# Will this change to a Trainium2 kernel pass its check?

The kernel runs 3 model parts in a row (vith, minicpm2, bitnet) on the 8 cores of one Trainium2 chip. It is written with Tile and Bass and kept as a source tree under src/, which a build step joins into one file. The check builds it, runs it in the instruction-level simulator with the race detector on, and compares the outputs with a reference. The source before the change passes.

## The change

~~~diff
--- a/src/schedule.py
+++ b/src/schedule.py
@@ -27,12 +27,12 @@
 def _vith(k, stream):
     k.stage = "v_qkv"
     weave(k, "v_qkv0", v_qkv.run(k, V0), (stream.beside(6), 0, 1))
-    weave(k, "v_qkv1", v_qkv.run(k, V1), (stream.beside(6), 0, 1))
+    weave(k, "v_qkv1", v_qkv.run(k, V1), (stream.beside(5), 0, 1))
     weave(k, "m_tables", m_tables.turn(k))
     weave(k, "b_tables", b_tables.build(k))
     k.stage = "v_attn"
     mixed = {}
-    weave(k, "v_attn", v_attention.run(k, mixed), (stream.beside(8, 2), 0, 1), (warm(k, banks.SUM, 10, 1), 0, 1), (by(3, v_oproj.run(k, V0, mixed=mixed)), 7, 1))
+    weave(k, "v_attn", v_attention.run(k, mixed), (stream.beside(10), 0, 1), (warm(k, banks.SUM, 10, 1), 0, 1), (by(3, v_oproj.run(k, V0, mixed=mixed)), 7, 1))
     v_oproj.share(k, V0)
     weave(k, "v_oproj1", v_oproj.run(k, V1, banks=banks.HIGH))
     v_oproj.share(k, V1)
@@ -42,11 +42,11 @@
     weave(k, "v_norm1", b_cache.turns(k, keys), (v_norms.second(k, V1), 2, 1), (m_mlp.clear(k), 7, 1))
     v_norms.share(k, V1)
     k.stage = "v_mlp"
-    weave(k, "v_up0", v_mlp.up(k, V0), (stream.beside(6), 0, 1))
-    weave(k, "v_down0", v_mlp.down(k, V0), (stream.beside(5), 0, 1))
+    weave(k, "v_up0", v_mlp.up(k, V0), (stream.beside(3), 0, 1))
+    weave(k, "v_down0", v_mlp.down(k, V0))
     v_oproj.share(k, V0)
     weave(k, "v_up1", v_mlp.up(k, V1, banks=banks.HIGH[:2]))
-    weave(k, "v_down1", v_mlp.down(k, V1, every=5), (_v0_to_m(k), 1, 1), (stream.beside(4), 0, 1))
+    weave(k, "v_down1", v_mlp.down(k, V1, every=5), (_v0_to_m(k), 1, 1), (stream.beside(3), 0, 1))
     m_norms.share(k, A)
     m_norms.share(k, B)
     v_oproj.share(k, V1)
@@ -70,12 +70,12 @@
     m_norms.share(k, A)
     weave(k, "v_rows1", v_output.turn(k, V1, banks.TURNS))
     v_output.store(k, V1)
-    weave(k, "m_gatea", m_mlp.gate_up(k, A, every=12, lag=1), (m_attention.run(k, B, (2,)), 0, 1), (stream.beside(5), 0, 1))
+    weave(k, "m_gatea", m_mlp.gate_up(k, A, every=12, lag=1), (m_attention.run(k, B, (2,)), 0, 1), (stream.beside(6, 2), 0, 1))
     weave(k, "m_downa", m_mlp.down(k, A))
     m_oproj.share(k, A)
     weave(k, "m_oprojb", m_oproj.run(k, B, banks=banks.HIGH))
     m_oproj.share(k, B)
-    weave(k, "m_qkvc", m_qkv.run(k, C))
+    weave(k, "m_qkvc", m_qkv.run(k, C), (stream.beside(5, 2), 0, 1))
     k.stage = "m_c"
     weave(k, "b_first", _a_to_bitnet(k), (warm(k, 0, 2, 2), 0, 1))
     b_norms.share(k)
@@ -85,10 +85,10 @@
     yield from b_norms.first(k, k.dve.count)
 def _bitnet(k, stream):
     k.stage = "b_attn"
-    weave(k, "b_qkv", b_qkv.run(k), (stream.beside(5, 3, "dve"), 0, 1), (b_norms.keep_input(k), 0, 1))
+    weave(k, "b_qkv", b_qkv.run(k), (b_norms.keep_input(k), 0, 1))
     b_qkv.share(k)
     b_norms.slices(k)
-    weave(k, "m_attnc1", m_attention.run(k, C, (1,)), (warm(k, 0, 4, 2), 0, 1))
+    weave(k, "m_attnc1", m_attention.run(k, C, (1,)), (stream.beside(6, 2), 0, 1), (warm(k, 0, 4, 2), 0, 1))
     m_output.store(k, A)
     weave(k, "b_rope", b_rope.run(k), (warm(k, 3, 2, 2), 0, 1))
     weave(k, "m_norm2b", m_norms.second(k, B), (warm(k, 0, 2, 2), 0, 1))
@@ -97,7 +97,7 @@
     weave(k, "b_mix", b_mix.run(k))
     b_mix.share(k)
     k.stage = "b_oproj"
-    weave(k, "m_attnc2", m_attention.run(k, C, (2,)), (m_mlp.gate_up(k, B, 0, 2, every=12), 0, 1), (stream.beside(10, 4), 3, 1))
+    weave(k, "m_attnc2", m_attention.run(k, C, (2,)), (m_mlp.gate_up(k, B, 0, 2, every=12), 0, 1), (stream.beside(11, 4), 3, 1))
     weave(k, "m_oprojc", m_oproj.run(k, C, banks=banks.WIDE))
     m_oproj.share(k, C)
     weave(k, "b_oproj", b_oproj.run(k))
~~~

## Review

The diff moves stream.beside calls between weaves in src/schedule.py and changes their arguments, so the stream's pieces land at other places in the instruction order. Where is beside defined, and which lines of src/ name the stream?

~~~text
$ grep -rnE 'beside|[Ss]tream\b' src
src/main.py:6:from src.common.stream import Stream
src/main.py:20:        run(k, Stream(k, vith.LOADS + bitnet.KEYS + minicpm2.LOADS + bitnet.LOADS, STAGES))
src/minicpm2/plan.py:3:from src.common.stream import Load
src/schedule.py:9:def _start(k, stream):
src/schedule.py:14:    stream.now(3)
src/schedule.py:27:def _vith(k, stream):
src/schedule.py:29:    weave(k, "v_qkv0", v_qkv.run(k, V0), (stream.beside(6), 0, 1))
src/schedule.py:30:    weave(k, "v_qkv1", v_qkv.run(k, V1), (stream.beside(6), 0, 1))
src/schedule.py:35:    weave(k, "v_attn", v_attention.run(k, mixed), (stream.beside(8, 2), 0, 1), (warm(k, banks.SUM, 10, 1), 0, 1), (by(3, v_oproj.run(k, V0, mixed=mixed)), 7, 1))
src/schedule.py:45:    weave(k, "v_up0", v_mlp.up(k, V0), (stream.beside(6), 0, 1))
src/schedule.py:46:    weave(k, "v_down0", v_mlp.down(k, V0), (stream.beside(5), 0, 1))
src/schedule.py:49:    weave(k, "v_down1", v_mlp.down(k, V1, every=5), (_v0_to_m(k), 1, 1), (stream.beside(4), 0, 1))
src/schedule.py:60:def _minicpm2(k, stream):
src/schedule.py:63:    weave(k, "m_attna", m_attention.run(k, A), (m_qkv.run(k, B), 0, 1), (stream.beside(8, 2), 0, 1), (v_output.turn(k, V0, (2, 2)), 0, 1))
src/schedule.py:73:    weave(k, "m_gatea", m_mlp.gate_up(k, A, every=12, lag=1), (m_attention.run(k, B, (2,)), 0, 1), (stream.beside(5), 0, 1))
src/schedule.py:86:def _bitnet(k, stream):
src/schedule.py:88:    weave(k, "b_qkv", b_qkv.run(k), (stream.beside(5, 3, "dve"), 0, 1), (b_norms.keep_input(k), 0, 1))
src/schedule.py:100:    weave(k, "m_attnc2", m_attention.run(k, C, (2,)), (m_mlp.gate_up(k, B, 0, 2, every=12), 0, 1), (stream.beside(10, 4), 3, 1))
src/schedule.py:114:    weave(k, "b_gate", b_mlp.gate(k), (stream.beside(8, 4, "dve"), 0, 1))
src/schedule.py:132:def run(k, stream):
src/schedule.py:134:    _start(k, stream)
src/schedule.py:135:    _vith(k, stream)
src/schedule.py:136:    _minicpm2(k, stream)
src/schedule.py:137:    _bitnet(k, stream)
src/common/stream.py:15:class Stream:
src/common/stream.py:39:    def beside(self, count, each=1, behind="pe"):
src/vith/plan.py:3:from src.common.stream import Load
src/bitnet/plan.py:3:from src.common.stream import Load
~~~

The grep places beside at src/common/stream.py:39 in class Stream, and the stream list is vith.LOADS, bitnet.KEYS, minicpm2.LOADS, bitnet.LOADS from src/main.py:20. What does beside issue per count, what does its third argument make a load wait on, and where is an ordering guard set?

~~~text
$ cat -n src/common/stream.py | sed -n '1,60p'
1	from src.common.section import section
2	RING = 6
3	class Load:
4	    def __init__(self, name, src, stage, view=lambda t: t[:], cut=1):
5	        self.name, self.src, self.stage, self.view, self.cut = name, src, stage, view, cut
6	    def pieces(self):
7	        return [(self, i) for i in range(self.cut)]
8	    def operands(self, k, i):
9	        dst, src = self.view(k.sb[self.name]), self.src(k)
10	        if self.cut == 1:
11	            return dst, src
12	        n = dst.shape[1]
13	        lo, hi = i * n // self.cut, (i + 1) * n // self.cut
14	        return dst[:, lo:hi], src[:, lo:hi]
15	class Stream:
16	    def __init__(self, k, loads, stages):
17	        self.k, self.stages = k, stages
18	        self.queue = [piece for load in loads for piece in load.pieces()]
19	        self.issued, self.counts = 0, {}
20	        self.ring = [k.tc.alloc_semaphore(f"load{i}") for i in range(RING)]
21	    def _issue(self):
22	        k, (load, i) = self.k, self.queue.pop(0)
23	        assert self.stages.index(load.stage) <= self.stages.index(k.stage), f"{load.name} is not due in {k.stage}"
24	        if self.counts.get("section") is not k.done:
25	            self.counts = {"section": k.done}
26	        slot = self.issued % RING
27	        sem, before = self.ring[slot], self.counts.get(slot, 0)
28	        if before:
29	            k.nc.sync.wait_ge(sem, before)
30	        dst, src = load.operands(k, i)
31	        k.nc.sync.dma_start(dst, src).then_inc(sem, 16)
32	        self.counts[slot] = before + 16
33	        k.done.setdefault((sem, before + 16), []).append(k.sb[load.name][:])
34	        self.issued += 1
35	    def now(self, count):
36	        for _ in range(count):
37	            with section(self.k, f"load_{self.issued}"):
38	                self._issue()
39	    def beside(self, count, each=1, behind="pe"):
40	        k = self.k
41	        line = getattr(k, behind)
42	        while not line.count:
43	            yield
44	        while count > 0:
45	            k.nc.sync.wait_ge(line.sem, line.count)
46	            for _ in range(min(each, count)):
47	                self._issue()
48	            count -= each
49	            yield
~~~

Each load asserts its stage is not later than k.stage, waits on its ring semaphore where the slot was already used in the section, then registers in k.done; beside puts a wait on a count of the line named by behind before each group of loads. Which stage changes and which remaining beside counts surround the hunks of src/schedule.py?

~~~text
$ cat -n src/schedule.py | sed -n '1,80p'
1	from src.bitnet import cache as b_cache, down as b_down, mix as b_mix, mlp as b_mlp, norms as b_norms, oproj as b_oproj, qkv as b_qkv, rope as b_rope, scores as b_scores, tables as b_tables
2	from src.common import banks, consts, vectors
3	from src.common.matmul import by, warm
4	from src.common.parts import A, B, C, V0, V1
5	from src.common.section import weave
6	from src.minicpm2 import attention as m_attention, mlp as m_mlp, norms as m_norms, oproj as m_oproj, output as m_output, qkv as m_qkv, tables as m_tables
7	from src.vith import attention as v_attention, embed, mlp as v_mlp, norms as v_norms, oproj as v_oproj, output as v_output, qkv as v_qkv
8	STAGES = ["start", "v_qkv", "v_attn", "v_mlp", "m_ab", "m_c", "b_attn", "b_oproj", "b_mlp", "tail", "end"]
9	def _start(k, stream):
10	    embed.load(k)
11	    embed.load_vectors(k)
12	    weave(k, "vectors_clear", vectors.clear(k))
13	    consts.build(k)
14	    stream.now(3)
15	    vectors.load(k)
16	    weave(k, "embed", embed.turn(k))
17	    for half in (V0, V1):
18	        weave(k, f"v_first{half.name}", v_norms.first(k, half))
19	        v_norms.share(k, half)
20	    m_tables.load(k, k.nc.sync)
21	    b_tables.load(k, k.nc.sync)
22	    m_tables.build(k)
23	    weave(k, "vectors", vectors.turn(k, 3))
24	    for half in (V0, V1):
25	        weave(k, f"v_bias{half.name}", v_norms.add_bias(k, half, "vith_b_o"))
26	    weave(k, "warm_start", warm(k, 3, 1, 8))
27	def _vith(k, stream):
28	    k.stage = "v_qkv"
29	    weave(k, "v_qkv0", v_qkv.run(k, V0), (stream.beside(6), 0, 1))
30	    weave(k, "v_qkv1", v_qkv.run(k, V1), (stream.beside(6), 0, 1))
31	    weave(k, "m_tables", m_tables.turn(k))
32	    weave(k, "b_tables", b_tables.build(k))
33	    k.stage = "v_attn"
34	    mixed = {}
35	    weave(k, "v_attn", v_attention.run(k, mixed), (stream.beside(8, 2), 0, 1), (warm(k, banks.SUM, 10, 1), 0, 1), (by(3, v_oproj.run(k, V0, mixed=mixed)), 7, 1))
36	    v_oproj.share(k, V0)
37	    weave(k, "v_oproj1", v_oproj.run(k, V1, banks=banks.HIGH))
38	    v_oproj.share(k, V1)
39	    weave(k, "v_norm0", v_norms.second(k, V0))
40	    v_norms.share(k, V0)
41	    keys = [(lo, min(60, lo + 8), (5, 6, 3, 4)[i % 4], i % 2 == 0) for i, lo in enumerate(range(0, 60, 8))]
42	    weave(k, "v_norm1", b_cache.turns(k, keys), (v_norms.second(k, V1), 2, 1), (m_mlp.clear(k), 7, 1))
43	    v_norms.share(k, V1)
44	    k.stage = "v_mlp"
45	    weave(k, "v_up0", v_mlp.up(k, V0), (stream.beside(6), 0, 1))
46	    weave(k, "v_down0", v_mlp.down(k, V0), (stream.beside(5), 0, 1))
47	    v_oproj.share(k, V0)
48	    weave(k, "v_up1", v_mlp.up(k, V1, banks=banks.HIGH[:2]))
49	    weave(k, "v_down1", v_mlp.down(k, V1, every=5), (_v0_to_m(k), 1, 1), (stream.beside(4), 0, 1))
50	    m_norms.share(k, A)
51	    m_norms.share(k, B)
52	    v_oproj.share(k, V1)
53	def _v0_to_m(k):
54	    yield from v_output.finish(k, V0)
55	    for part in (A, B):
56	        yield from m_norms.first(k, part, k.dve.count)
57	def _v1_to_m(k):
58	    yield from v_output.finish(k, V1)
59	    yield from m_norms.first(k, C, k.dve.count)
60	def _minicpm2(k, stream):
61	    k.stage = "m_ab"
62	    weave(k, "m_qkva", warm(k, 3, 1, 8), (m_qkv.run(k, A), 0, 1), (m_norms.keep_input(k, A), 0, 1))
63	    weave(k, "m_attna", m_attention.run(k, A), (m_qkv.run(k, B), 0, 1), (stream.beside(8, 2), 0, 1), (v_output.turn(k, V0, (2, 2)), 0, 1))
64	    v_output.store(k, V0)
65	    weave(k, "m_oproja", m_oproj.run(k, A))
66	    m_oproj.share(k, A)
67	    weave(k, "m_firstc", _v1_to_m(k), (m_norms.keep_input(k, B), 3, 1))
68	    m_norms.share(k, C)
69	    weave(k, "m_attnb01", m_attention.run(k, B, (0, 1)), (m_norms.second(k, A), 3, 1), (m_norms.keep_input(k, C), 1, 1), (warm(k, 0, 6, 2), 0, 1))
70	    m_norms.share(k, A)
71	    weave(k, "v_rows1", v_output.turn(k, V1, banks.TURNS))
72	    v_output.store(k, V1)
73	    weave(k, "m_gatea", m_mlp.gate_up(k, A, every=12, lag=1), (m_attention.run(k, B, (2,)), 0, 1), (stream.beside(5), 0, 1))
74	    weave(k, "m_downa", m_mlp.down(k, A))
75	    m_oproj.share(k, A)
76	    weave(k, "m_oprojb", m_oproj.run(k, B, banks=banks.HIGH))
77	    m_oproj.share(k, B)
78	    weave(k, "m_qkvc", m_qkv.run(k, C))
79	    k.stage = "m_c"
80	    weave(k, "b_first", _a_to_bitnet(k), (warm(k, 0, 2, 2), 0, 1))
~~~

The Stream class pops loads from its queue in fixed order and checks the stage of each, so positions matter. Which stages and weaves close src/schedule.py?

~~~text
$ cat -n src/schedule.py | sed -n '81,140p'
81	    b_norms.share(k)
82	    weave(k, "m_attnc0", m_attention.run(k, C, (0,)), (m_output.turn(k, A, (1, 2)), 0, 1), (warm(k, 0, 4, 2), 0, 1))
83	def _a_to_bitnet(k):
84	    yield from m_output.finish(k, A)
85	    yield from b_norms.first(k, k.dve.count)
86	def _bitnet(k, stream):
87	    k.stage = "b_attn"
88	    weave(k, "b_qkv", b_qkv.run(k), (stream.beside(5, 3, "dve"), 0, 1), (b_norms.keep_input(k), 0, 1))
89	    b_qkv.share(k)
90	    b_norms.slices(k)
91	    weave(k, "m_attnc1", m_attention.run(k, C, (1,)), (warm(k, 0, 4, 2), 0, 1))
92	    m_output.store(k, A)
93	    weave(k, "b_rope", b_rope.run(k), (warm(k, 3, 2, 2), 0, 1))
94	    weave(k, "m_norm2b", m_norms.second(k, B), (warm(k, 0, 2, 2), 0, 1))
95	    m_norms.share(k, B)
96	    weave(k, "b_scores", b_scores.run(k, banks.B_KEYS, banks.B_ROWS, banks.B_BACK), (warm(k, 0, 2, 2), 0, 1))
97	    weave(k, "b_mix", b_mix.run(k))
98	    b_mix.share(k)
99	    k.stage = "b_oproj"
100	    weave(k, "m_attnc2", m_attention.run(k, C, (2,)), (m_mlp.gate_up(k, B, 0, 2, every=12), 0, 1), (stream.beside(10, 4), 3, 1))
101	    weave(k, "m_oprojc", m_oproj.run(k, C, banks=banks.WIDE))
102	    m_oproj.share(k, C)
103	    weave(k, "b_oproj", b_oproj.run(k))
104	    b_oproj.share(k)
105	    weave(k, "m_gateb1", m_mlp.gate_up(k, B, 2, 4, every=12))
106	    weave(k, "m_downb", m_mlp.down(k, B, banks=banks.WIDE))
107	    m_oproj.share(k, B)
108	    k.stage = "b_mlp"
109	    weave(k, "b_norm2", b_norms.second(k), (warm(k, 0, 2, 2), 0, 1))
110	    b_norms.share(k)
111	    weave(k, "m_norm2c", m_norms.second(k, C), (warm(k, 0, 2, 2), 0, 1))
112	    m_norms.share(k, C)
113	    weave(k, "warm_b_gate", warm(k, 3, 1, 8))
114	    weave(k, "b_gate", b_mlp.gate(k), (stream.beside(8, 4, "dve"), 0, 1))
115	    weave(k, "m_finb", m_output.finish(k, B))
116	    weave(k, "b_up", b_mlp.up(k), (m_output.turn(k, B, (2, 7)), 1, 1))
117	    b_mlp.share(k)
118	    m_output.store(k, B)
119	    v_output.to_dram(k)
120	    m_output.to_dram(k, A, B)
121	    k.stage = "tail"
122	    weave(k, "m_gatec", m_mlp.gate_up(k, C, every=12))
123	    for first in (True, False):
124	        weave(k, f"m_downc{first}", m_mlp.down(k, C, banks=(0, 1, 3), half=first))
125	        m_mlp.share_half(k, C, first)
126	    weave(k, "b_down", b_down.run(k))
127	    b_down.store(k)
128	    for first in (True, False):
129	        weave(k, f"m_finc{first}", m_output.finish(k, C, half=first))
130	        weave(k, f"m_rowsc{first}", m_output.turn(k, C, banks.TURNS, half=first))
131	        m_output.store_last(k, C, half=first)
132	def run(k, stream):
133	    k.stage = "start"
134	    _start(k, stream)
135	    _vith(k, stream)
136	    _minicpm2(k, stream)
137	    _bitnet(k, stream)
~~~

Stream pops pieces in list order, and Load takes name, source, stage, view and cut. Which Load entries, with their stages and cuts, do the plans under src/ list, and what are the stages named in STAGES?

~~~text
$ grep -rnE 'Load\(|LOADS|KEYS\b|STAGES|cut=' src
src/main.py:8:from src.schedule import STAGES, run
src/main.py:15:    arena = Arena(nc, consts.ENTRIES + vectors.ENTRIES + norm.ENTRIES + vith.ENTRIES + minicpm2.ENTRIES + bitnet.ENTRIES, STAGES)
src/main.py:20:        run(k, Stream(k, vith.LOADS + bitnet.KEYS + minicpm2.LOADS + bitnet.LOADS, STAGES))
src/minicpm2/plan.py:63:LOADS = [
src/minicpm2/plan.py:64:    Load("m_wqkv", _tiles("minicpm2_w_q", cols=slice(0, 128)), "v_qkv", _part(0, 128)),
src/minicpm2/plan.py:65:    Load("m_wqkv", _tiles("minicpm2_w_k"), "v_qkv", _part(128, 192)),
src/minicpm2/plan.py:66:    Load("m_wqkv", _tiles("minicpm2_w_q", cols=slice(128, 192)), "v_qkv", _part(192, 256)),
src/minicpm2/plan.py:67:    Load("m_wqkv", _tiles("minicpm2_w_v"), "v_qkv", _part(256, 320)),
src/minicpm2/plan.py:68:    Load("m_wo01", lambda k: k.ins["minicpm2_w_o"][0:128, :], "v_attn"),
src/minicpm2/plan.py:69:    Load("m_wo2", lambda k: k.ins["minicpm2_w_o"][128:192, :], "v_attn", lambda t: t[0:64, :]),
src/minicpm2/plan.py:70:    Load("m_wgate", _tiles("minicpm2_w_gate"), "v_attn", cut=4),
src/minicpm2/plan.py:71:    Load("m_wup", _tiles("minicpm2_w_up"), "v_attn", cut=4),
src/minicpm2/plan.py:72:    Load("m_wdown", lambda k: k.ins["minicpm2_w_down"][0:384, :].rearrange("(t p) m -> p t m", p=128), "v_attn", lambda t: t[:, 0:3, :], cut=3),
src/minicpm2/plan.py:73:    Load("m_wdown", lambda k: k.ins["minicpm2_w_down"][384:480, :], "v_attn", lambda t: t[32:128, 3, :]),
src/schedule.py:8:STAGES = ["start", "v_qkv", "v_attn", "v_mlp", "m_ab", "m_c", "b_attn", "b_oproj", "b_mlp", "tail", "end"]
src/schedule.py:96:    weave(k, "b_scores", b_scores.run(k, banks.B_KEYS, banks.B_ROWS, banks.B_BACK), (warm(k, 0, 2, 2), 0, 1))
src/common/banks.py:10:B_KEYS, B_ROWS, B_BACK = (2, 3), (4, 5), (6, 7)
src/common/stream.py:4:    def __init__(self, name, src, stage, view=lambda t: t[:], cut=1):
src/vith/plan.py:47:LOADS = [
src/vith/plan.py:48:    Load("v_wv", _perm("vith_w_v"), "start"),
src/vith/plan.py:49:    Load("v_wq", _perm("vith_w_q"), "start"),
src/vith/plan.py:50:    Load("v_wk", _perm("vith_w_k"), "start"),
src/vith/plan.py:51:    Load("v_wo", _rows("vith_w_o", DIM), "start"),
src/vith/plan.py:52:    Load("v_wup", _rows("vith_w_up"), "start", cut=5),
src/vith/plan.py:53:    Load("v_wdown", _rows("vith_w_down"), "start", cut=5),
src/bitnet/plan.py:56:KEYS = [Load("b_kraw", _pairs("bitnet_k_past"), "v_qkv", cut=6)]
src/bitnet/plan.py:57:LOADS = [
src/bitnet/plan.py:58:    Load("b_wqkv", _tiles("bitnet_w_q"), "m_ab", _part(0, Q_COLS), cut=5),
src/bitnet/plan.py:59:    Load("b_wqkv", _tiles("bitnet_w_k"), "m_ab", _part(Q_COLS, KV_END)),
src/bitnet/plan.py:60:    Load("b_wqkv", _tiles("bitnet_w_v"), "m_ab", _part(KV_END, QKV)),
src/bitnet/plan.py:61:    Load("b_v", _pairs("bitnet_v_past"), "m_ab", cut=6),
src/bitnet/plan.py:62:    Load("b_wo", _tiles("bitnet_w_o"), "b_attn", cut=5),
src/bitnet/plan.py:63:    Load("b_wgate", _tiles("bitnet_w_gate"), "b_oproj", cut=5),
src/bitnet/plan.py:64:    Load("b_wup", _tiles("bitnet_w_up"), "b_oproj", cut=5),
src/bitnet/plan.py:65:    Load("b_wdown", _tiles("bitnet_w_down", HID), "b_mlp", cut=8),
~~~

The lists give 14, 6, 18 and 36 pieces; with the new counts of src/schedule.py the m_qkvc group ends at a total of 49, which is piece 48 counting from 0; b_v is pieces 45 to 50 and b_wo is 51 to 55, so stages look in time. Where do section and weave get set, and who else uses k.done?

~~~text
$ grep -rnE 'k\.done|def (section|weave|by|warm)|class |\.sync\.|k\.(pe|dve) ?=' src
src/minicpm2/output.py:22:    k.nc.sync.dma_start(k.outs[1][rows, :], k.dram["m_out"][rows, :], cond=k.is_rank0)
src/minicpm2/output.py:28:    k.nc.sync.dma_start(k.outs[1][part.cols, cols].rearrange("(r n) f -> n r f", n=part.width), rows_all)
src/common/parts.py:2:class Part:
src/common/section.py:3:class Line:
src/common/section.py:13:class Lines:
src/common/section.py:24:def section(k, name):
src/common/section.py:27:    k.done = {}
src/common/section.py:28:    with k.tc.tile_critical(name=name, done=k.done):
src/common/section.py:32:                k.done.setdefault((line.sem, line.count), [])
src/common/section.py:33:def weave(k, name, main, *others):
src/common/arena.py:5:def bytes_of(shape, dtype):
src/common/arena.py:35:class Arena:
src/common/stream.py:3:class Load:
src/common/stream.py:15:class Stream:
src/common/stream.py:24:        if self.counts.get("section") is not k.done:
src/common/stream.py:25:            self.counts = {"section": k.done}
src/common/stream.py:29:            k.nc.sync.wait_ge(sem, before)
src/common/stream.py:31:        k.nc.sync.dma_start(dst, src).then_inc(sem, 16)
src/common/stream.py:33:        k.done.setdefault((sem, before + 16), []).append(k.sb[load.name][:])
src/common/stream.py:45:            k.nc.sync.wait_ge(line.sem, line.count)
src/common/attention.py:7:class Unit:
src/common/matmul.py:25:def by(steps, stage):
src/common/matmul.py:29:def warm(k, bank, steps, count):
src/common/kernel.py:3:class Kernel:
src/vith/output.py:14:    k.nc.sync.dma_start(k.outs[0][:, :], k.dram["v_out"][:, :], cond=k.is_rank0)
src/vith/embed.py:7:    pid = k.nc.sync.partition_id()
src/vith/embed.py:10:        k.nc.sync.dma_start(k.sb["v_xtok"][part.slots, :], k.ins["vith_x"][bass.ds(pid * part.width + part.first, part.width), :])
src/build.py:43:class Module:
src/build.py:112:            self.edit(n.lineno, line.index(n.name.encode(), line.index(b"class " if isinstance(n, ast.ClassDef) else b"def ", n.col_offset) + 4), n.name, self.prefix + n.name)
src/bitnet/down.py:20:    k.nc.sync.dma_start(k.outs[2][:, :].rearrange("n (r f) -> n r f", r=CORES), sb["b_outall"][:])
src/bitnet/scores.py:5:class _Half:
src/bitnet/views.py:2:def by_pair(ap):
~~~

Stream takes section from src/common/section.py and resets its ring counts when k.done changes. What does a section wait for and clear at its end, and does weave run every generator beside the first to exhaustion?

~~~text
$ cat -n src/common/section.py | sed -n '1,75p'
1	from contextlib import contextmanager
2	SETS = 3
3	class Line:
4	    def __init__(self, tc, name):
5	        self.sem, self.count = tc.alloc_semaphore(name), 0
6	    def mark(self, inst):
7	        inst.then_inc(self.sem, 1)
8	        self.count += 1
9	        return self.count
10	def wait(engine, line, count):
11	    if count:
12	        engine.wait_ge(line.sem, count)
13	class Lines:
14	    def __init__(self, tc):
15	        self.sets = [{n: Line(tc, f"{n}{i}") for n in ("pe", "act", "dve", "pool")} for i in range(SETS)]
16	        self.turn = 0
17	    def next(self):
18	        self.turn += 1
19	        lines = self.sets[self.turn % SETS]
20	        for line in lines.values():
21	            line.count = 0
22	        return lines
23	@contextmanager
24	def section(k, name):
25	    lines = k.lines.next()
26	    k.pe, k.act, k.dve, k.pool = (lines[n] for n in ("pe", "act", "dve", "pool"))
27	    k.done = {}
28	    with k.tc.tile_critical(name=name, done=k.done):
29	        yield
30	        for line in lines.values():
31	            if line.count:
32	                k.done.setdefault((line.sem, line.count), [])
33	def weave(k, name, main, *others):
34	    with section(k, name):
35	        for i, _ in enumerate(main):
36	            for stage, first, every in others:
37	                if i >= first and (i - first) % every == 0:
38	                    next(stage, None)
39	        for stage, _, _ in others:
40	            for _ in stage:
41	                pass
~~~

A section in src/common/section.py rotates three sets of lines and hands k.done to tile_critical, adding an empty list for an engine line's nonzero count that has no entry yet; weave drains every other generator. The file showed no clear. Where do the libraries name tile_critical and its done argument?

~~~text
$ grep -rnE 'tile_critical|\bdone\b' lib/concourse
(library or docs, not printed)
~~~

The grep placed class Arena at src/common/arena.py:35, built in src/main.py:15 from entries and STAGES. How does it place tiles by stage, and can two tiles share bytes within one stage or only across a stage end?

~~~text
$ cat -n src/common/arena.py | sed -n '1,80p'
1	from concourse import mybir
2	from src.common.hw import BF16, F32
3	ALIGN = 64
4	SPARE = 1024
5	def bytes_of(shape, dtype):
6	    n = mybir.dt.size(dtype)
7	    for d in shape[1:]:
8	        n *= d
9	    return -(-n // ALIGN) * ALIGN
10	def lay(entries, stages, base, limit):
11	    spans = {}
12	    for order, (name, shape, dtype, first, last) in enumerate(entries):
13	        a, b = stages.index(first), stages.index(last)
14	        assert a <= b and name not in spans, name
15	        spans[name] = (bytes_of(shape, dtype), a, b, order)
16	    queue = sorted(spans, key=lambda n: (-(spans[n][2] - spans[n][1]) * spans[n][0], spans[n][3]))
17	    for _ in range(50):
18	        placed, out = [], {}
19	        for name in queue:
20	            size, a, b, _ = spans[name]
21	            at = base
22	            for lo, hi in sorted((lo, hi) for lo, hi, c, d in placed if not (d < a or b < c)):
23	                if lo - at >= size:
24	                    break
25	                at = max(at, hi)
26	            if at + size > limit:
27	                break
28	            placed.append((at, at + size, a, b))
29	            out[name] = at
30	        else:
31	            return out, max(hi for _, hi, _, _ in placed)
32	        queue.remove(name)
33	        queue.insert(max(0, len(out) // 2), name)
34	    raise AssertionError(f"{name}: no room for {size} bytes")
35	class Arena:
36	    def __init__(self, nc, entries, stages):
37	        base = -(-nc.sbuf_base // ALIGN) * ALIGN
38	        at, top = lay(entries, stages, base, nc.sbuf_usable_end - SPARE)
39	        print(f"SBUF plan: {top - base} bytes from {base} of {nc.sbuf_usable_end}")
40	        self.slab = nc.alloc_sbuf_tensor("arena", [128, (top - nc.sbuf_base) // 2], BF16)
41	        self.sb = {e[0]: nc.alloc_sbuf_tensor_at(e[0], list(e[1]), e[2], offset=at[e[0]]) for e in entries}
42	        self.name_of = {t.name: n for n, t in self.sb.items()}
43	        self.banks = [nc.alloc_psum_tensor(f"bank{i}", [128, 512], F32) for i in range(8)]
44	    def __getitem__(self, name):
45	        return self.sb[name]
~~~

Arena shares bytes only between tiles whose stage spans are disjoint, so a load must sit inside its span. The library grep pointed to tile_rust.pyi:849 and 854 for tile_critical and its done argument. What does the stub show of the waits of tile_critical?

~~~text
$ cat -n lib/concourse/tile_rust.pyi | sed -n '847,910p'
(library or docs, not printed)
~~~

Arena takes each tile's first and last stage from entries, and the bitnet loads at src/bitnet/plan.py:56-65 carry stage names. Until which stage do b_wqkv, b_v and b_wo live, and does the first stage of each entry match the stage of its load?

~~~text
$ cat -n src/bitnet/plan.py | sed -n '10,66p'
10	    ("b_kraw", (128, PAIRS, DIM), BF16, "v_qkv", "v_mlp"),
11	    ("b_kt", (128, PAIRS, PAST), BF16, "v_attn", "b_attn"),
12	    ("b_v", (128, PAIRS, DIM), BF16, "m_ab", "b_attn"),
13	    ("b_wqkv", (128, TILES, QKV), BF16, "m_ab", "b_attn"),
14	    ("b_wo", (128, TILES, OUT_COLS), BF16, "b_attn", "b_oproj"),
15	    ("b_wgate", (128, TILES, HIDDEN), BF16, "b_oproj", "tail"),
16	    ("b_wup", (128, TILES, HIDDEN), BF16, "b_oproj", "tail"),
17	    ("b_wdown", (HID, CORES * HID_TILES, OUT_COLS), BF16, "b_mlp", "end"),
18	    ("b_trig", (128, 2), BF16, "start", "v_qkv"),
19	    ("b_sgn", (128, 2), F32, "start", "v_qkv"),
20	    ("b_rot", (128, 128), BF16, "start", "b_attn"),
21	    ("b_x", (128, TILES, MINE), F32, "m_c", "tail"),
22	    ("b_h", (128, TILES, MINE), BF16, "m_c", "tail"),
23	    ("b_hall", (128, CORES, TILES * MINE), BF16, "m_ab", "tail"),
24	    ("b_ht", (128, TILES, SEQS), BF16, "b_attn", "tail"),
25	    ("b_xtok", (MINE, WIDTH), BF16, "m_c", "b_attn"),
26	    ("b_xs", (SEQS, OUT_COLS), BF16, "m_ab", "tail"),
27	    ("b_x1s", (SEQS, OUT_COLS), F32, "b_oproj", "end"),
28	    ("b_qkv", (SEQS, QKV), BF16, "b_attn", "b_attn"),
29	    ("b_mine", (MINE, CORES * QKV), BF16, "m_c", "b_mlp"),
30	    ("b_t", (128, QKV * CORES // DIM, MINE), BF16, "b_attn", "b_attn"),
31	    ("b_q", (128, HEADS, MINE), BF16, "b_attn", "b_attn"),
32	    ("b_k", (128, KV, MINE), F32, "b_attn", "b_attn"),
33	    ("b_prod", (128, COLS), F32, "b_attn", "b_attn"),
34	    ("b_st", (128, COLS), F32, "b_attn", "b_attn"),
35	    ("b_p", (HALF, 2, PAST + 2), BF16, "b_attn", "b_attn"),
36	    ("b_stat", (HALF, 8), F32, "b_attn", "b_attn"),
37	    ("b_pt", (128, COLS), BF16, "b_attn", "b_attn"),
38	    ("b_pn", (1, COLS), BF16, "b_attn", "b_attn"),
39	    ("b_mnew", (128, COLS), F32, "b_attn", "b_attn"),
40	    ("b_mix", (128, HEADS, MINE), BF16, "b_attn", "b_oproj"),
41	    ("b_y", (SEQS, OUT_COLS), BF16, "b_oproj", "b_oproj"),
42	    ("b_relu", (SEQS, HIDDEN), F32, "b_mlp", "tail"),
43	    ("b_hid", (SEQS, HIDDEN), BF16, "b_mlp", "tail"),
44	    ("b_hidt", (HID, HID_TILES * SEQS), BF16, "b_mlp", "end"),
45	    ("b_hidall", (HID, CORES, HID_TILES * SEQS), BF16, "b_mlp", "end"),
46	    ("b_out", (SEQS, OUT_COLS), BF16, "b_mlp", "end"),
47	    ("b_outall", (SEQS, CORES, OUT_COLS), BF16, "b_mlp", "end"),
48	]
49	def _tiles(name, p=128):
50	    return lambda k: k.ins[name][:, :].rearrange("(t p) m -> p t m", p=p)
51	def _part(lo, hi):
52	    return lambda t: t[:, :, lo:hi]
53	def _pairs(name):
54	    return lambda k: k.ins[name][:, :, :, :].rearrange("b h s e -> s (b h) e")
55	KV_END = Q_COLS + KV_COLS
56	KEYS = [Load("b_kraw", _pairs("bitnet_k_past"), "v_qkv", cut=6)]
57	LOADS = [
58	    Load("b_wqkv", _tiles("bitnet_w_q"), "m_ab", _part(0, Q_COLS), cut=5),
59	    Load("b_wqkv", _tiles("bitnet_w_k"), "m_ab", _part(Q_COLS, KV_END)),
60	    Load("b_wqkv", _tiles("bitnet_w_v"), "m_ab", _part(KV_END, QKV)),
61	    Load("b_v", _pairs("bitnet_v_past"), "m_ab", cut=6),
62	    Load("b_wo", _tiles("bitnet_w_o"), "b_attn", cut=5),
63	    Load("b_wgate", _tiles("bitnet_w_gate"), "b_oproj", cut=5),
64	    Load("b_wup", _tiles("bitnet_w_up"), "b_oproj", cut=5),
65	    Load("b_wdown", _tiles("bitnet_w_down", HID), "b_mlp", cut=8),
66	]
~~~

The stub showed only the signature of tile_critical, so its waits stay unread; the plan lines gave b_v and b_wqkv from m_ab to b_attn and b_wo from b_attn to b_oproj. Which lines of src/ read or write the tiles whose loads move, and does any come earlier than the new load?

~~~text
$ grep -rnE '"(b_v|b_wqkv|b_wo|b_kraw|b_wgate|b_wup|m_wqkv|m_wo01|m_wo2|m_wgate|m_wup|m_wdown|v_wup|v_wdown)"' src
src/minicpm2/mlp.py:11:    jobs = [(m, w) for m in range(lo, hi, each) for w in ("m_wgate", "m_wup")]
src/minicpm2/mlp.py:20:        if w == "m_wgate":
src/minicpm2/mlp.py:35:    k.finish(pe=[*PRODUCTS, "m_wgate", "m_wup", f"m_hall{n}"], act=[*PRODUCTS, "m_gate"], dve=[*PRODUCTS, "m_gate", f"m_hid{n}"])
src/minicpm2/mlp.py:39:    k.dve.mark(k.nc.vector.memset(k.sb["m_wdown"][0:32, HID_TILES - 1, :], 0.0))
src/minicpm2/mlp.py:40:    k.dve.mark(k.nc.vector.memset(k.sb["m_wo2"][64:128, :], 0.0))
src/minicpm2/mlp.py:41:    k.finish(dve=["m_wdown", "m_wo2"])
src/minicpm2/mlp.py:48:        lambda s, m: sb["m_wdown"][:, s, m * 128 : (m + 1) * 128], lambda s: sb[f"m_hid{n}"][:, s, :],
src/minicpm2/mlp.py:49:        HID_TILES, banks, ["m_wdown", f"m_hid{n}"], every,
src/minicpm2/plan.py:11:    ("m_wqkv", (128, TILES, PARTS), BF16, "v_qkv", "m_c"),
src/minicpm2/plan.py:12:    ("m_wo01", (128, WIDTH), BF16, "v_attn", "b_mlp"),
src/minicpm2/plan.py:13:    ("m_wo2", (128, WIDTH), BF16, "v_attn", "b_mlp"),
src/minicpm2/plan.py:14:    ("m_wgate", (128, TILES, HIDDEN), BF16, "v_attn", "tail"),
src/minicpm2/plan.py:15:    ("m_wup", (128, TILES, HIDDEN), BF16, "v_attn", "tail"),
src/minicpm2/plan.py:16:    ("m_wdown", (128, HID_TILES, WIDTH), BF16, "v_attn", "tail"),
src/minicpm2/plan.py:64:    Load("m_wqkv", _tiles("minicpm2_w_q", cols=slice(0, 128)), "v_qkv", _part(0, 128)),
src/minicpm2/plan.py:65:    Load("m_wqkv", _tiles("minicpm2_w_k"), "v_qkv", _part(128, 192)),
src/minicpm2/plan.py:66:    Load("m_wqkv", _tiles("minicpm2_w_q", cols=slice(128, 192)), "v_qkv", _part(192, 256)),
src/minicpm2/plan.py:67:    Load("m_wqkv", _tiles("minicpm2_w_v"), "v_qkv", _part(256, 320)),
src/minicpm2/plan.py:68:    Load("m_wo01", lambda k: k.ins["minicpm2_w_o"][0:128, :], "v_attn"),
src/minicpm2/plan.py:69:    Load("m_wo2", lambda k: k.ins["minicpm2_w_o"][128:192, :], "v_attn", lambda t: t[0:64, :]),
src/minicpm2/plan.py:70:    Load("m_wgate", _tiles("minicpm2_w_gate"), "v_attn", cut=4),
src/minicpm2/plan.py:71:    Load("m_wup", _tiles("minicpm2_w_up"), "v_attn", cut=4),
src/minicpm2/plan.py:72:    Load("m_wdown", lambda k: k.ins["minicpm2_w_down"][0:384, :].rearrange("(t p) m -> p t m", p=128), "v_attn", lambda t: t[:, 0:3, :], cut=3),
src/minicpm2/plan.py:73:    Load("m_wdown", lambda k: k.ins["minicpm2_w_down"][384:480, :], "v_attn", lambda t: t[32:128, 3, :]),
src/minicpm2/qkv.py:9:        mm = k.nc.tensor.matmul(ps, lhsT=k.sb["m_wqkv"][:, t, lo : lo + rows], rhs=h[:, :, t, :], start=t == 0, stop=t == TILES - 1)
src/minicpm2/qkv.py:63:        pe=[0, 1, f"m_hall{part.name}", "m_wqkv", "m_turn", "m_raw", "m_kq", "m_vt", "swap", "ident"],
src/minicpm2/oproj.py:6:    w, mix = (sb["m_wo01"], sb["m_wo2"]), (sb[f"m_mix01{n}"], sb[f"m_mix2{n}"])
src/minicpm2/oproj.py:10:        2, banks, ["m_wo01", "m_wo2", f"m_mix01{n}", f"m_mix2{n}"],
src/vith/mlp.py:12:    groups = [(128, part.count, [[(sb["v_wup"][:, t, m * 128 : (m + 1) * 128], h[:, :, t, :]) for t in range(TILES)]]) for m in range(lo, hi)]
src/vith/mlp.py:21:    k.finish(pe=[*banks, "v_wup", f"v_hall{n}"], act=[*banks, "vec", f"v_hid{n}"])
src/vith/mlp.py:26:        lambda s, m: sb["v_wdown"][:, s, m * 128 : (m + 1) * 128], lambda s: sb[f"v_hid{n}"][:, s, :],
src/vith/mlp.py:27:        HID_TILES, PRODUCTS, ["v_wdown", f"v_hid{n}"], every,
src/vith/plan.py:16:    ("v_wup", (128, TILES, HIDDEN), BF16, "start", "v_mlp"),
src/vith/plan.py:17:    ("v_wdown", (128, HID_TILES, WIDTH), BF16, "start", "v_mlp"),
src/vith/plan.py:52:    Load("v_wup", _rows("vith_w_up"), "start", cut=5),
src/vith/plan.py:53:    Load("v_wdown", _rows("vith_w_down"), "start", cut=5),
src/bitnet/mix.py:18:        mm = pe.matmul(out[:, c : c + 4], lhsT=sb["b_v"][:, pair, :], rhs=sb["b_pt"][:, c : c + 4], start=True, stop=True)
src/bitnet/mix.py:21:    k.finish(pe=[*B_MIX, "b_v", "b_pt", "b_pn", "ones"], dve=[*B_MIX, "b_mnew", "b_t", "b_mix"])
src/bitnet/mlp.py:13:    v = yield from product.run(k, ps, sb["b_ht"], sb["b_wgate"], ready)
src/bitnet/mlp.py:18:    k.finish(pe=[B_GATE, "b_ht", "b_wgate"], dve=["b_ht", "b_hall"], act=[B_GATE, "b_ht", "b_hall", "b_relu"])
(62 lines in all)
~~~

The tile grep, cut at 40 of 62 lines, showed readers of the m_ weights, b_v and b_wgate, and none ahead of its new load; it did not show the readers of b_wqkv, b_wo and b_kraw. Stage asserts, totals and most moves close on printed lines; the internals of tile_critical remain open. Does the changed kernel pass the check?

## Verdict

1. The change touches only stream.beside calls: their weaves and their arguments. src/common/stream.py pops pieces in list order: 14 vith, 6 b_kraw, 18 minicpm2, 36 bitnet, 74 in total. Totals issued, old: 3, 9, 15, 23, 29, 34, 38, 46, 51, 56, 66, 74. New: 3, 9, 14, 24, 27, 30, 38, 44, 49, 55, 66, 74. All pieces are issued.
2. Stage assert, line 23: piece 23 (m_wqkv) is due in v_qkv; pieces 38-50 are due in m_ab; b_wo, 51-55, starts in b_attn during m_attnc1; 56-65 in b_oproj. It holds.
3. Late data: v_wdown ends at 13 in v_qkv1; m_wo01 and m_wo2 come in v_up0; m_wgate, m_wup and m_wdown end at 37 in m_attna, before m_gatea; b_wqkv, 38-44, ends in m_qkvc, before b_qkv; b_v ends at 50 in m_attnc1, before b_mix; b_wo ends in m_attnc2, before b_oproj.
4. Overwrite: only piece 23 moves to an earlier weave, into a tile live since v_qkv. The others stay in their weave or move to a later one, inside arena spans; m_mlp.clear still precedes the m_wdown load.
5. Ring: line 29 waits for the earlier count before reusing a slot, and counts restart per section. How tile_critical treats the ring's semaphores from one section to the next was not read; it weighs as open, but the old code also reused the ring across sections.
6. Waits: beside waits for counts already marked, and weave drains the rest, so a cycle is unlikely.
7. The heaviest risk is late data, closed by step 3 for the tiles it names. Likely passes.

Forecast: passes.

## The check

~~~text
tile_stack_vith_minicpm2_bitnet.py: 50 modules, 1744 lines
Relative error of output 0 in the simulator: 3.357e-03
Relative error of output 1 in the simulator: 3.805e-03
Relative error of output 2 in the simulator: 6.495e-03
1 passed
~~~

## What the pass rests on

The check passed, as the answer said. The piece that bears most weight is likely 44, the value part of b_wqkv, which the m_qkvc group issues first, as the last piece of b_wqkv before b_qkv; the earlier list was cut before its reader. Which lines of src/ read b_wqkv and b_wo, and on which engine?

~~~text
$ grep -rnE 'b_wqkv|b_wo\b|b_kraw' src/bitnet
src/bitnet/plan.py:10:    ("b_kraw", (128, PAIRS, DIM), BF16, "v_qkv", "v_mlp"),
src/bitnet/plan.py:13:    ("b_wqkv", (128, TILES, QKV), BF16, "m_ab", "b_attn"),
src/bitnet/plan.py:14:    ("b_wo", (128, TILES, OUT_COLS), BF16, "b_attn", "b_oproj"),
src/bitnet/plan.py:56:KEYS = [Load("b_kraw", _pairs("bitnet_k_past"), "v_qkv", cut=6)]
src/bitnet/plan.py:58:    Load("b_wqkv", _tiles("bitnet_w_q"), "m_ab", _part(0, Q_COLS), cut=5),
src/bitnet/plan.py:59:    Load("b_wqkv", _tiles("bitnet_w_k"), "m_ab", _part(Q_COLS, KV_END)),
src/bitnet/plan.py:60:    Load("b_wqkv", _tiles("bitnet_w_v"), "m_ab", _part(KV_END, QKV)),
src/bitnet/plan.py:62:    Load("b_wo", _tiles("bitnet_w_o"), "b_attn", cut=5),
src/bitnet/cache.py:10:            tr = nc.tensor.transpose(ps[:, c * 128 : (c + 1) * 128], k.sb["b_kraw"][:, lo + c, :], k.sb["ident"][:])
src/bitnet/cache.py:13:        k.finish(pe=[bank, "b_kraw", "ident"], **{"act" if by_act else "dve": [bank, "b_kt"]})
src/bitnet/qkv.py:11:    v = yield from product.run(k, ps, sb["b_ht"], sb["b_wqkv"], ready)
src/bitnet/qkv.py:16:    k.finish(pe=[B_QKV, "b_ht", "b_wqkv"], dve=[B_QKV, "b_ht", "b_hall", "b_qkv"], act=[B_QKV, "b_ht", "b_hall", "b_qkv"])
src/bitnet/oproj.py:12:    v = yield from product.run(k, ps, sb["b_ht"], sb["b_wo"], ready)
src/bitnet/oproj.py:17:    k.finish(pe=[B_OPROJ, "b_ht", "b_wo"], dve=[B_OPROJ, "b_ht", "b_hall", "b_xs", "b_x1s"], act=[B_OPROJ, "b_ht", "b_hall", "b_y"])
~~~

The grep shows b_wqkv read by product.run at src/bitnet/qkv.py:11 and listed under pe in k.finish at line 16, and b_wo read in src/bitnet/oproj.py:12. If the m_qkvc group is put into m_attnc1, after b_qkv, does the check report the read of b_wqkv, and under which name?

The five pieces beside m_qkvc include piece 44, the value columns of b_wqkv, and bring the total to 49 before b_qkv reads that tile at src/bitnet/qkv.py:11. The patch keeps the piece order and the final total of 74 but issues these five in m_attnc1, after b_qkv. The stage assert permits this, since it bounds only how early a load is issued. The product of b_qkv should then read columns that were never loaded through b_wqkv, a bad read.

~~~diff
--- a/src/schedule.py
+++ b/src/schedule.py
@@ -75,7 +75,7 @@
     m_oproj.share(k, A)
     weave(k, "m_oprojb", m_oproj.run(k, B, banks=banks.HIGH))
     m_oproj.share(k, B)
-    weave(k, "m_qkvc", m_qkv.run(k, C), (stream.beside(5, 2), 0, 1))
+    weave(k, "m_qkvc", m_qkv.run(k, C))
     k.stage = "m_c"
     weave(k, "b_first", _a_to_bitnet(k), (warm(k, 0, 2, 2), 0, 1))
     b_norms.share(k)
@@ -88,7 +88,7 @@
     weave(k, "b_qkv", b_qkv.run(k), (b_norms.keep_input(k), 0, 1))
     b_qkv.share(k)
     b_norms.slices(k)
-    weave(k, "m_attnc1", m_attention.run(k, C, (1,)), (stream.beside(6, 2), 0, 1), (warm(k, 0, 4, 2), 0, 1))
+    weave(k, "m_attnc1", m_attention.run(k, C, (1,)), (stream.beside(11, 2), 0, 1), (warm(k, 0, 4, 2), 0, 1))
     m_output.store(k, A)
     weave(k, "b_rope", b_rope.run(k), (warm(k, 3, 2, 2), 0, 1))
     weave(k, "m_norm2b", m_norms.second(k, B), (warm(k, 0, 2, 2), 0, 1))
~~~

Bad read: the simulator should stop in b_qkv on a PE read of b_wqkv, value columns, as uninitialized or potentially conflicting with an earlier tensor in those bytes; the build should pass.

~~~text
tile_stack_vith_minicpm2_bitnet.py: 50 modules, 1744 lines
E   concourse.bass_interp.WorkerFailure: Worker process crashed during simulation: 3 (exit code 1), 4 (exit code 1), 5 (exit code 1), 6 (exit code 1), 7 (exit code 1)
E   Worker 3 raised RuntimeError: Attempt to read data for sbuf tensor timed_kernel/b_wqkv_218 (id: 131) accessed memory that's potentially conflicting with
E     - timed_kernel/v_wup_126 (debug: Some(OpDebugInfo(OpDebugInfoData { op_name: None, tensorizer_id: None, filename: Some("tile_stack_vith_minicpm2_bitnet.py"), lineno: Some(56), bass_funcname: Some("common_arena__Arena.__init__"), kernel_name: Some("test_tile_stack_vith_minicpm2_bitnet:timed_kernel"), 
E    [len(self.mem_ids) = 165]
E   caused by RuntimeError: in instruction I-2643: OpDebugInfo(OpDebugInfoData { op_name: None, tensorizer_id: None, filename: Some("tile_stack_vith_minicpm2_bitnet.py"), lineno: Some(393), bass_funcname: Some("bitnet_product__run"), kernel_name: Some("test_tile_stack_vith_minicpm2_bitnet:timed_kernel"), 
E   (The other workers' errors are in this exception's `raised`, and on stderr.)
1 failed
~~~

## Why

The change passes, as forecast. Stream in src/common/stream.py pops pieces in fixed order, so the places and counts of its calls in src/schedule.py decide which pieces are issued before each reader. Before b_qkv the total is 49; counting from 0, piece 44, the value columns of b_wqkv, has been issued in m_qkvc. With the five pieces of m_qkvc moved to m_attnc1, that total fell to 44, and worker 3 stopped in bitnet_product__run: its read of b_wqkv met bytes potentially conflicting with v_wup. The stage assert did not stop this, since it bounds only how early a piece is issued. The runs do not isolate the other moved loads, the ring semaphores or the pe waits. In these runs, the kernel held where all b_wqkv pieces were issued before b_qkv, and failed where the last of them came after it.

Read before the verdict: src/common/stream.py:1-60, src/schedule.py:1-80, src/schedule.py:81-140, src/common/section.py:1-75, src/common/arena.py:1-80, lib/concourse/tile_rust.pyi:847-910, src/bitnet/plan.py:10-66.
